# Will this change to a Trainium2 kernel pass its check?

The kernel runs 3 model parts in a row (pythia1b, helium, granmoe) on the 8 cores of one Trainium2 chip. It is written with Tile and Bass and kept as a source tree under src/, which a build step joins into one file. The check builds it, runs it in the instruction-level simulator with the race detector on, and compares the outputs with a reference. The source before the change passes.

## The change

~~~diff
--- a/src/helium/body.py
+++ b/src/helium/body.py
@@ -16,6 +16,7 @@
     k.joined, k.gated = [None] * 7, [None] * 7
     k.act.preload_act_table_set("natural_log_exp_and_others")
     filled = gate_up.together(k, (0, 1, 2))
+    k.g0 = filled
     norm.root(k, 1)
     k.act.preload_act_table_set("silu_and_others")
     gate_up.scale(k, 0, filled)
@@ -26,6 +27,8 @@
             halves = [(slice(96 * n, 96 * n + 96), k.a["piece_b"][:, n, :]) for n in range(2)]
             k.pieces_b = to_rows(k, k.a["own_b"], halves, 1, ("dve", "dve"), k.folded_b)
         gate_up.scale(k, f + 2, filled if f == 0 else gate_up.single(k, f + 2))
+        if f == 1:
+            k.g3 = k.now("pe")
     gate_up.join(k, 4)
     gate_up.join(k, 5)
     gate_up.scale(k, 6, gate_up.single(k, 6))
--- a/src/schedule.py
+++ b/src/schedule.py
@@ -31,32 +31,33 @@
         exchange.all_sent(k)
     store.decoded(k)
 def layer_one(k):
-    exchange.beacon(k, "start")
-    exchange.record(k, 0)
-    k.hold(k.act, k.now("sp"))
     for sp_half, act_half in zip(load.prompt(k, 0), load.prompt(k, 1)):
         k.stream.load(k.sp, *sp_half)
         k.stream.load(k.act, *act_half)
     vectors.load_gains(k)
     vectors.load_small(k)
-    prompt.front(k)
-    exchange.beacon(k, "normed", k.normed[1])
-    exchange.record(k, 1)
-    k.stream.feed(load.projections(k) + load.up(k) + load.out(k), k.normed[1])
+    k.stream.feed(load.projections(k) + load.up(k) + load.out(k))
     vectors.load_rest(k)
     k.stream.feed(g_load.projections(k) + g_load.past(k, "k_past", "k_past"))
+    prompt.front(k)
     prompt.projections(k)
     k.stream.feed(h_load.gate(k) + h_load.up_low(k), k.k_filled)
     prompt.attention_and_up(k)
+    exchange.beacon(k, "kfilled", k.k_filled)
     k.hold(k.pool, k.softmax_done)
     project.clear(k)
     second.up_first_half(k)
+    exchange.beacon(k, "up", k.up_done)
+    k.stream.feed(h_load.up_high(k), k.up_done)
+    exchange.record(k, 0, 1)
     second.down_second_half(k)
     second.turn_keys(k)
+    exchange.beacon(k, "keys", k.keys_read)
+    exchange.record(k, 2)
     k.folded_b = [second.gather_half_b(k, lane) for lane in range(2)][-1]
     prepare.repeat_keys(k)
-    rest = h_load.up_high(k) + h_load.down(k) + g_load.past(k, "v_past", "v_stage") + g_load.output(k)
-    k.stream.feed(rest, arrival(k, "y1"), sent(k, "y1"), k.keys_read)
+    rest = h_load.down(k) + g_load.past(k, "v_past", "v_stage") + g_load.output(k)
+    k.rest = rest
     second.down_early(k, range(0, 8, 2))
     h_body.squares(k, 0)
     second.down_early(k, range(8, 16, 2))
@@ -65,6 +66,11 @@
 def layer_two(k):
     h_body.inputs(k)
     h_body.gate_and_up(k)
+    exchange.beacon(k, "g0", k.g0)
+    exchange.beacon(k, "g3", k.g3)
+    exchange.record(k, 3)
+    k.stream.feed(k.rest, arrival(k, "y1"), sent(k, "y1"), k.keys_read)
+    exchange.record(k, 4)
     exchange.signal(k, "gated", k.gate_up_done)
     prepare.clear_parts(k)
     h_body.down_first(k)
~~~

## Review

The change moves feeds and beacons in src/schedule.py and adds k.g0, k.g3 and k.rest. The first question is what the whole of src/schedule.py looks like before the change and in which order its calls stand.

~~~text
$ cat -n src/schedule.py | sed -n '1,80p'
1	from src.common import consts, exchange, store, vectors
2	from src.common.exchange import arrival, row_transfer, sent
3	from src.granmoe import body as g_body
4	from src.granmoe import finish as g_finish
5	from src.granmoe import load as g_load
6	from src.granmoe import prepare
7	from src.granmoe import project
8	from src.helium import body as h_body
9	from src.helium import load as h_load
10	from src.pythia1b import load, prompt, second
11	def run(k):
12	    with k.open("constants", ends=("pool",)):
13	        consts.emit(k)
14	        prepare.constants(k)
15	    with k.open("stack") as section:
16	        layer_one(k)
17	        layer_two(k)
18	        layer_three(k)
19	        section.finish("x w_v w_q w_k h_a h_m", k.up_done)
20	        section.finish("w_gate h_up_lo h_up_hi", k.gate_up_done)
21	        store.rows_landed(k, section, "rows_b", arrival(k, "part_h1"))
22	        section.finish("rows_early", k.piece_early)
23	        section.finish("rows_h0 rows_h1", *k.pieces_h)
24	    store.prompt_b(k)
25	    for rows, out in (("rows_early", store.prompt_early), ("rows_h0", store.helium_0), ("rows_h1", store.helium_1), ("rows_late", store.prompt_late)):
26	        with k.open(rows) as section:
27	            store.rows_landed(k, section, rows)
28	        out(k)
29	    with k.open("final"):
30	        g_finish.fold(k, 1)
31	        exchange.all_sent(k)
32	    store.decoded(k)
33	def layer_one(k):
34	    exchange.beacon(k, "start")
35	    exchange.record(k, 0)
36	    k.hold(k.act, k.now("sp"))
37	    for sp_half, act_half in zip(load.prompt(k, 0), load.prompt(k, 1)):
38	        k.stream.load(k.sp, *sp_half)
39	        k.stream.load(k.act, *act_half)
40	    vectors.load_gains(k)
41	    vectors.load_small(k)
42	    prompt.front(k)
43	    exchange.beacon(k, "normed", k.normed[1])
44	    exchange.record(k, 1)
45	    k.stream.feed(load.projections(k) + load.up(k) + load.out(k), k.normed[1])
46	    vectors.load_rest(k)
47	    k.stream.feed(g_load.projections(k) + g_load.past(k, "k_past", "k_past"))
48	    prompt.projections(k)
49	    k.stream.feed(h_load.gate(k) + h_load.up_low(k), k.k_filled)
50	    prompt.attention_and_up(k)
51	    k.hold(k.pool, k.softmax_done)
52	    project.clear(k)
53	    second.up_first_half(k)
54	    second.down_second_half(k)
55	    second.turn_keys(k)
56	    k.folded_b = [second.gather_half_b(k, lane) for lane in range(2)][-1]
57	    prepare.repeat_keys(k)
58	    rest = h_load.up_high(k) + h_load.down(k) + g_load.past(k, "v_past", "v_stage") + g_load.output(k)
59	    k.stream.feed(rest, arrival(k, "y1"), sent(k, "y1"), k.keys_read)
60	    second.down_early(k, range(0, 8, 2))
61	    h_body.squares(k, 0)
62	    second.down_early(k, range(8, 16, 2))
63	    second.send_early(k)
64	    h_body.squares(k, 1)
65	def layer_two(k):
66	    h_body.inputs(k)
67	    h_body.gate_and_up(k)
68	    exchange.signal(k, "gated", k.gate_up_done)
69	    prepare.clear_parts(k)
70	    h_body.down_first(k)
71	    gated = arrival(k, "gated")
72	    jobs = [row_transfer(k.a["piece_b"][:, n, :], k.a["rows_b"][:, n]) for n in range(2)]
73	    exchange.to_root(k, [exchange.Job("rows_b", jobs, (*k.pieces_b, gated))])
74	    exchange.gather(k, "x", k.a["send_x"], k.a["recv_x"], k.shared, gated)
75	    h_body.early_rows(k)
76	    g_body.take(h_body.down_lane(k, 0))
77	    h_body.send_lane(k, 0)
78	    exchange.to_root(k, [exchange.Job("rows_early", [row_transfer(k.a["piece_early"], k.a["rows_early"])], (k.piece_early,))])
79	    prepare.sort_values(k)
80	def layer_three(k):
~~~

This look asks which files in src/ define or use the beacon, record, feed and hold functions, and which lines define them.

~~~text
$ grep -rnE 'beacon|record|\.feed\(|def feed|def hold|\.hold\(|k_filled|up_done|keys_read|normed|y1' src
src/schedule.py:19:        section.finish("x w_v w_q w_k h_a h_m", k.up_done)
src/schedule.py:20:        section.finish("w_gate h_up_lo h_up_hi", k.gate_up_done)
src/schedule.py:34:    exchange.beacon(k, "start")
src/schedule.py:35:    exchange.record(k, 0)
src/schedule.py:36:    k.hold(k.act, k.now("sp"))
src/schedule.py:43:    exchange.beacon(k, "normed", k.normed[1])
src/schedule.py:44:    exchange.record(k, 1)
src/schedule.py:45:    k.stream.feed(load.projections(k) + load.up(k) + load.out(k), k.normed[1])
src/schedule.py:47:    k.stream.feed(g_load.projections(k) + g_load.past(k, "k_past", "k_past"))
src/schedule.py:49:    k.stream.feed(h_load.gate(k) + h_load.up_low(k), k.k_filled)
src/schedule.py:51:    k.hold(k.pool, k.softmax_done)
src/schedule.py:59:    k.stream.feed(rest, arrival(k, "y1"), sent(k, "y1"), k.keys_read)
src/schedule.py:68:    exchange.signal(k, "gated", k.gate_up_done)
src/common/kit.py:21:    def hold(self, engine, *marks):
src/common/kit.py:27:        self.hold(getattr(self, engine), mark)
src/common/kit.py:32:        self.hold(self.pe, *self.banks[number].free)
src/common/stream.py:10:        k.hold(queue, *after)
src/common/stream.py:12:            k.hold(queue, slot.now())
src/common/stream.py:16:    def feed(self, loads, *after):
src/common/order.py:63:def hold(k, engine, marks):
src/common/vectors.py:39:    k.hold(k.pe, k.small["gains"].now())
src/common/vectors.py:41:    k.hold(k.act, k.done("pe", _transposed(k, "rows_ln", 8, 8, ln)))
src/common/vectors.py:47:    k.hold(k.pe, k.small["trig"].now(), k.small["biases"].now())
src/common/vectors.py:63:    k.hold(k.act, k.done("pe", last))
src/common/vectors.py:71:    k.hold(k.pool, k.biases_made)
src/common/fold.py:11:    k.hold(k.dve, k.now("dve"))
src/common/fold.py:21:    k.hold(k.pe, *ready)
src/common/fold.py:30:        k.hold(on, turned[-1 if one else m])
src/common/exchange.py:13:    k.hold(k.pool, *after)
src/common/exchange.py:49:        k.hold(k.pool, sent(k, name))
src/common/exchange.py:50:    k.pool.wait_ge(k.beacon_sent, len(k.beacons))
src/common/exchange.py:71:def beacon(k, name, *after):
src/common/exchange.py:72:    sems = [k.tc.alloc_semaphore(f"beacon_{name}_{r}") for r in range(CORES)]
src/common/exchange.py:73:    if not hasattr(k, "beacons"):
src/common/exchange.py:74:        k.beacons, k.beacon_sent = [], k.tc.alloc_semaphore("beacon_sent")
src/common/exchange.py:75:    k.beacons.append(sems)
src/common/exchange.py:83:        k.pool.remote_sem_update(sems[rank], k.beacon_sent, root.pnc, root.rid, mask)
src/common/exchange.py:87:def record(k, *which):
src/common/exchange.py:88:    for sems in [k.beacons[w] for w in which]:
src/common/store.py:5:    k.hold(k.sp, arrival(k, rows), *more)
(135 lines in all)
~~~

The schedule showed the old order, with the start beacon, act hold and normed record at lines 34 to 44, and the grep placed beacon and record in src/common/exchange.py. The question is who waits and who increments in beacon and record.

~~~text
$ cat -n src/common/exchange.py | sed -n '1,80p'
1	from typing import NamedTuple
2	from concourse.libnrt import PhysicalAddress
3	from concourse.replica_groups import get_dma_mask_from_physical, logical_to_physical_core_id
4	from src.common.order import Mark
5	from src.common.shapes import CORES, OWN
6	NODE_CORES, ALL_ENGINES = 128, 16
7	class Port:
8	    def __init__(self, k, name):
9	        self.arrived, self.sent = (k.tc.alloc_semaphore(f"{kind}_{name}") for kind in ("arrived", "sent"))
10	        self.total, self.own = 0, k.pool.remote_dma_broadcast_local_sem_inc
11	def _open(k, name, after):
12	    port = k.ports[name] = Port(k, name)
13	    k.hold(k.pool, *after)
14	    return port
15	def _send(k, name, out, in_, after, **pattern):
16	    port = _open(k, name, after)
17	    inst = k.pool.remote_dma_broadcast_einops(out, in_, port.arrived, port.sent, **pattern)
18	    port.total = inst.ins.remote_sem_inc()
19	class Job(NamedTuple):
20	    name: str
21	    transfers: list
22	    after: tuple
23	    from_root: bool = True
24	def to_root(k, jobs):
25	    ports = [Port(k, job.name) for job in jobs]
26	    for port, job in zip(ports, jobs):
27	        senders = range(0 if job.from_root else 1, CORES)
28	        port.total, port.own = sum(_engines(r) for r in senders) * len(job.transfers), ALL_ENGINES * len(job.transfers)
29	        k.ports[job.name] = port
30	    for arm in k.pool.switch_core_id(n=NODE_CORES):
31	        rank = arm.logical % CORES
32	        root = PhysicalAddress.from_phys(logical_to_physical_core_id(arm.logical - rank))
33	        mask = get_dma_mask_from_physical(arm.pa.phys, root.phys)
34	        assert mask.bit_count() == _engines(rank)
35	        for port, job in zip(ports, jobs):
36	            for mark in job.after:
37	                k.pool.wait_ge(mark.sem, mark.value)
38	            sent = 0
39	            if rank or job.from_root:
40	                for to, source in job.transfers:
41	                    k.pool.remote_dma(to(rank), source, port.arrived, port.sent, root.pnc, root.rid, mask)
42	                    sent += _engines(rank)
43	            if rank:
44	                k.pool.sem_inc(port.arrived, port.total)
45	            if sent < port.own:
46	                k.pool.sem_inc(port.sent, port.own - sent)
47	def all_sent(k):
48	    for name in k.ports:
49	        k.hold(k.pool, sent(k, name))
50	    k.pool.wait_ge(k.beacon_sent, len(k.beacons))
51	def _engines(rank):
52	    return ALL_ENGINES if rank < CORES // 2 else 8
53	def arrival(k, name):
54	    return Mark(k.ports[name].arrived, k.ports[name].total, None)
55	def sent(k, name):
56	    return Mark(k.ports[name].sent, k.ports[name].own, None)
57	def signal(k, name, *after):
58	    port = _open(k, name, after)
59	    inst = k.pool.remote_sem_update_broadcast(port.arrived, port.sent)
60	    port.total = inst.ins.remote_sem_inc()
61	def scatter(k, name, send, recv, *after):
62	    _send(k, name, recv, send, after, rearrange="R p S t -> S p R t")
63	def lane_of(ap, lane):
64	    return ap.rearrange("p (i j) t -> p j i t", j=2)[:, lane]
65	def both_lanes(ap):
66	    return ap.rearrange("p (i j) t -> p i (j t)", j=2)
67	def gather(k, name, mine, every, *after):
68	    _send(k, name, every, mine, after, repeat="R p f -> S p R f")
69	def row_transfer(piece, rows):
70	    return lambda rank: rows[:, rank * OWN : (rank + 1) * OWN], piece
71	def beacon(k, name, *after):
72	    sems = [k.tc.alloc_semaphore(f"beacon_{name}_{r}") for r in range(CORES)]
73	    if not hasattr(k, "beacons"):
74	        k.beacons, k.beacon_sent = [], k.tc.alloc_semaphore("beacon_sent")
75	    k.beacons.append(sems)
76	    for arm in k.pool.switch_core_id(n=NODE_CORES):
77	        rank = arm.logical % CORES
78	        root = PhysicalAddress.from_phys(logical_to_physical_core_id(arm.logical - rank))
79	        mask = get_dma_mask_from_physical(arm.pa.phys, root.phys)
80	        mask &= -mask
~~~

The grep placed feed in src/common/stream.py from line 16. The question is how feed chooses queues and on which marks each load waits.

~~~text
$ cat -n src/common/stream.py | sed -n '1,60p'
1	from src.common.order import Count
2	SLOTS = 8
3	class Stream:
4	    def __init__(self, k):
5	        self.k, self.next = k, 0
6	        self.slots = [Count(k, f"stream_{n}", step=16) for n in range(SLOTS)]
7	    def load(self, queue, name, out, in_, *after):
8	        k, slot = self.k, self.slots[self.next % SLOTS]
9	        self.next += 1
10	        k.hold(queue, *after)
11	        if slot.value:
12	            k.hold(queue, slot.now())
13	        k.loaded[name] = slot.mark(queue.dma_start(out=out, in_=in_))
14	    def marks(self, name):
15	        return [mark for part, mark in self.k.loaded.items() if part.rstrip("0123456789") == name]
16	    def feed(self, loads, *after):
17	        for name, out, in_ in loads:
18	            self.load(self.k.sp, name, out, in_, *after)
~~~

The memory offsets of the tiles are not yet known. The question is which files the tree holds, so that the memory plan can be found.

~~~text
$ wc -l src/*
    1 src/NAME
  206 src/build.py
   64 src/common/arena.py
   30 src/common/consts.py
   91 src/common/exchange.py
   34 src/common/fold.py
   35 src/common/kit.py
   16 src/common/norms.py
   71 src/common/order.py
   12 src/common/shapes.py
   22 src/common/store.py
   18 src/common/stream.py
   72 src/common/vectors.py
    5 src/common/warm.py
   79 src/granmoe/attend.py
   38 src/granmoe/body.py
   14 src/granmoe/config.py
   22 src/granmoe/finish.py
   14 src/granmoe/load.py
   37 src/granmoe/plan.py
   64 src/granmoe/prepare.py
   54 src/granmoe/project.py
   50 src/helium/body.py
    5 src/helium/config.py
   23 src/helium/down.py
   12 src/helium/finish.py
   44 src/helium/gate_up.py
   18 src/helium/load.py
   26 src/helium/norm.py
   25 src/helium/plan.py
   23 src/main.py
   50 src/pythia1b/attend.py
    8 src/pythia1b/config.py
   46 src/pythia1b/finish.py
   20 src/pythia1b/load.py
   46 src/pythia1b/mlp.py
   29 src/pythia1b/norm.py
   60 src/pythia1b/plan.py
   39 src/pythia1b/project.py
   60 src/pythia1b/prompt.py
   14 src/pythia1b/rope.py
   46 src/pythia1b/second.py
   27 src/pythia1b/spread.py
   89 src/schedule.py
 1759 total
~~~

The earlier lines showed that stream.py feed puts every load on k.sp, rotating 8 slots. Hazards named so far are a lost normed[1] wait, beacon waits stuck on an engine, and memory reused early. The question is which queue record waits on.

~~~text
$ cat -n src/common/exchange.py | sed -n '70,91p'
70	    return lambda rank: rows[:, rank * OWN : (rank + 1) * OWN], piece
71	def beacon(k, name, *after):
72	    sems = [k.tc.alloc_semaphore(f"beacon_{name}_{r}") for r in range(CORES)]
73	    if not hasattr(k, "beacons"):
74	        k.beacons, k.beacon_sent = [], k.tc.alloc_semaphore("beacon_sent")
75	    k.beacons.append(sems)
76	    for arm in k.pool.switch_core_id(n=NODE_CORES):
77	        rank = arm.logical % CORES
78	        root = PhysicalAddress.from_phys(logical_to_physical_core_id(arm.logical - rank))
79	        mask = get_dma_mask_from_physical(arm.pa.phys, root.phys)
80	        mask &= -mask
81	        for mark in after:
82	            k.pool.wait_ge(mark.sem, mark.value)
83	        k.pool.remote_sem_update(sems[rank], k.beacon_sent, root.pnc, root.rid, mask)
84	        if rank:
85	            for r in range(CORES):
86	                k.pool.sem_inc(sems[r], 1)
87	def record(k, *which):
88	    for sems in [k.beacons[w] for w in which]:
89	        for r in (4, 0, 1, 5, 2, 6, 3, 7):
90	            k.sp.wait_ge(sems[r], 1)
91	            k.done("sp", k.sp.nop())
~~~

The file list named src/pythia1b/plan.py. The question is where the weights of the first layer and the normed data lie in memory and what shares those bytes.

~~~text
$ cat -n src/pythia1b/plan.py | sed -n '1,60p'
1	from src.common.arena import BF16, F32
2	from src.common.shapes import EARLY, HALF, LATE, OWN, P, T, TILES
3	BUFFERS = [
4	    ("x", "w1", 0, (P, 3, 2048), BF16, "front", "front"),
5	    ("w_v", "w1", 12288, (P, 2, 2048), BF16, "front", "qk"),
6	    ("w_q", "w1", 20480, (P, 2, 2048), BF16, "front", "qk"),
7	    ("w_k", "w1", 28672, (P, 2, 2048), BF16, "front", "qk"),
8	    ("h_a", "w1", 36864, (P, TILES, T), BF16, "front", "qk"),
9	    ("h_m", "w1", 49280, (P, TILES, T), BF16, "front", "up"),
10	    ("w_up", "w2", 0, (P, 2, 8192), BF16, "front", "up"),
11	    ("w_o", "w3", 0, (P, 2, 2048), BF16, "front", "decode"),
12	    ("w_down", "w3", 8192, (P, 8, 2048), BF16, "front", "decode"),
13	    ("hid_b", "act", 0, (P, 8, HALF), BF16, "attend", "down_b"),
14	    ("hid_a", "act", 3072, (P, 8, HALF), BF16, "up", "decode"),
15	    ("q_t", "act", 6144, (P, 2, T), BF16, "qk", "attend"),
16	    ("k_t", "act", 7680, (P, 2, T), BF16, "qk", "attend"),
17	    ("trig_raw", "act", 9216, (48, 2, 8, 32), BF16, "front", "front"),
18	    ("junk", "act", 12288, (P, 2048), BF16, "front", "front"),
19	    ("v_r", "act", 13824, (P, 3, OWN), BF16, "qk", "attend"),
20	    ("probs", "act", 11520, (P, 3, T), BF16, "attend", "attend"),
21	    ("probs_t", "act", 9216, (P, 3, T), BF16, "attend", "attend"),
22	    ("mix_t", "act", 15360, (P, 2, T), BF16, "attend", "decode"),
23	    ("rope_tab", "act", 16896, (64, 2, T), BF16, "front", "attend"),
24	    ("rope_tmp", "act", 18432, (64, 2, T), F32, "attend", "attend"),
25	    ("x_own", "act", 66176, (P, 3, OWN), BF16, "front", "decode"),
26	    ("send_b", "act", 21504, (P, TILES, HALF), BF16, "down_b", "down_a"),
27	    ("recv_b0", "act", 27648, (P, 8, HALF), BF16, "front", "down_a"),
28	    ("recv_b1", "act", 30720, (P, 8, HALF), BF16, "front", "down_a"),
29	    ("recv_y0", "act", 6144, (P, 8, HALF), BF16, "down_b", "decode"),
30	    ("recv_y1", "act", 9216, (P, 8, HALF), BF16, "down_b", "decode"),
31	    ("send_early", "w1", 56832, (P, TILES, EARLY), BF16, "down_b", "hdown"),
32	    ("recv_early", "act", 16896, (P, 8, 2 * EARLY), BF16, "down_b", "hdown"),
33	    ("send_late", "w1", 26624, (P, TILES, LATE), BF16, "hdown", "decode"),
34	    ("recv_late", "w1", 42496, (P, 8, 2 * LATE), BF16, "hdown", "decode"),
35	    ("own_b", "const", 4096, (P, 2, HALF), BF16, "down_b", "decode"),
36	    ("own_early", "const", 4864, (P, 2, EARLY), BF16, "hdown", "decode"),
37	    ("own_late", "const", 5376, (P, 2, LATE), BF16, "decode", "decode"),
38	    ("fold_tmp", "act", 12288, (P, 2, 2 * EARLY), F32, "down_b", "decode"),
39	    ("piece_b", "act", 67712, (96, 2, OWN), BF16, "gate_up", "hdown"),
40	    ("piece_early", "w1", 37376, (P, OWN), BF16, "hdown", "decode"),
41	    ("piece_late", "w1", 37888, (LATE, OWN), BF16, "decode", "decode"),
42	    ("rows_b", "w1", 14336, (96, 2, 2048), BF16, "hdown", "final"),
43	    ("rows_early", "w1", 28672, (P, 2048), BF16, "hdown", "final"),
44	    ("rows_late", "w1", 32768, (LATE, 2048), BF16, "hdown", "final"),
45	    ("gains", "const", 0, (P, 88), F32, "front", "final"),
46	    ("rows_ln", "const", 4096, (8, 1024), BF16, "front", "front"),
47	    ("rows_rms", "const", 6144, (12, OWN), BF16, "front", "front"),
48	    ("rows_qk", "const", 352, (2, OWN), BF16, "front", "front"),
49	    ("rows_up", "act", 18432, (1, 1024), BF16, "front", "front"),
50	    ("rows_out", "act", 20480, (3, OWN), BF16, "front", "front"),
51	    ("bias", "const", 928, (P, 20), F32, "front", "final"),
52	    ("stats", "const", 1024, (P, 2, 4, 6), F32, "front", "front"),
53	    ("moments", "const", 1312, (P, 2, 2), F32, "front", "front"),
54	    ("norm_scale", "const", 1344, (P, 3), F32, "front", "front"),
55	    ("act_sums", "const", 1376, (P, 4), F32, "front", "front"),
56	    ("row_max", "const", 1408, (P, 3, 2), F32, "front", "attend"),
57	    ("row_sum", "const", 1440, (P, 3, 2), F32, "front", "attend"),
58	]
59	GAIN_A, BIAS_A, GAIN_M, BIAS_M, GAIN_H, GAIN_G = 0, 16, 32, 48, 64, 80
60	B_Q, B_K, B_V, B_O, B_DOWN, B_UP, B_OUT = 0, 2, 4, 6, 8, 10, 18
~~~

The file list named src/helium/plan.py. The question is where h_up_hi and the second layer's weights lie and what they overlap.

~~~text
$ cat -n src/helium/plan.py | sed -n '1,25p'
1	from src.common.arena import BF16, F32
2	from src.common.shapes import HALF, OWN, P, TILES
3	from src.helium.config import HIDDEN
4	BUFFERS = [
5	    ("w_gate", "w1", 0, (P, 8, 2 * HIDDEN), BF16, "attend", "gate_up"),
6	    ("h_up_lo", "w1", 28160, (P, 6, 2 * HIDDEN), BF16, "attend", "gate_up"),
7	    ("h_up_hi", "w1", 49280, (P, 2, 2 * HIDDEN), BF16, "down_b", "gate_up"),
8	    ("h_down", "w2", 0, (P, 7, 2048), BF16, "down_b", "hdown"),
9	    ("h_sq", "act", 21504, (P, 2, 8, HALF), BF16, "gate_up", "gate_up"),
10	    ("h_in0", "act", 27648, (P, 8, HALF), BF16, "gate_up", "gate_up"),
11	    ("h_in1", "act", 30720, (P, 8, HALF), BF16, "gate_up", "gate_up"),
12	    ("h_hid", "act", 0, (P, 7, HALF), BF16, "gate_up", "hdown"),
13	    ("h_root", "act", 14336, (P, HALF), F32, "gate_up", "gate_up"),
14	    ("h_tmp0", "act", 33792, (P, 2, HALF), F32, "gate_up", "gate_up"),
15	    ("h_tmp1", "act", 35328, (P, 2, HALF), F32, "gate_up", "gate_up"),
16	    ("send_h", "act", 21504, (P, TILES, HALF), BF16, "hdown", "decode"),
17	    ("send_x", "const", 5632, (P, 192), BF16, "hdown", "decode"),
18	    ("recv_h0", "act", 27648, (P, 8, HALF), BF16, "hdown", "decode"),
19	    ("recv_h1", "act", 30720, (P, 8, HALF), BF16, "hdown", "decode"),
20	    ("recv_x", "w1", 22528, (P, 8, 192), BF16, "hdown", "decode"),
21	    ("own_h", "act", 14336, (P, 2, HALF), BF16, "decode", "decode"),
22	    ("piece_h", "w1", 25600, (96, 2, OWN), BF16, "decode", "decode"),
23	    ("rows_h0", "w1", 0, (96, 2048), BF16, "hdown", "final"),
24	    ("rows_h1", "w1", 4096, (96, 2048), BF16, "hdown", "final"),
25	]
~~~

The file list named src/granmoe/plan.py. The question is where the projections, k_past, v_stage and output weights lie.

~~~text
$ cat -n src/granmoe/plan.py | sed -n '1,37p'
1	from src.common.arena import BF16, F32
2	from src.common.shapes import P
3	from src.granmoe.config import COLUMNS, HEAD, LANES, NEW, PADDED, PAIRS, ROWS, SEQS, TILES
4	SMALL = 8192
5	BUFFERS = [
6	    ("k_past", "act", 36864, (ROWS, SEQS, LANES * HEAD), BF16, "front", "down_b"),
7	    ("v_stage", "act", 36864, (ROWS, SEQS, LANES * HEAD), BF16, "down_a", "decode"),
8	    ("v_past", "w1", 44544, (ROWS, LANES, SEQS * HEAD), BF16, "hdown", "decode"),
9	    ("g_wq", "act", 49152, (P, TILES, 2 * HEAD), BF16, "front", "up"),
10	    ("g_wk", "act", 51200, (P, TILES, HEAD), BF16, "front", "up"),
11	    ("g_wv", "act", 52224, (P, TILES, HEAD), BF16, "front", "up"),
12	    ("f_tmp", "act", 53248, (P, 2, TILES * HEAD), F32, "front", "up"),
13	    ("g_wo", "w2", 28672, (P, 2, 1024), BF16, "down_b", "final"),
14	    ("keys_t", "act", 49152, (P, PAIRS, COLUMNS), BF16, "down_b", "decode"),
15	    ("f_q", "act", 57984, (P, TILES, 2, 2 * HEAD), BF16, "front", "decode"),
16	    ("f_k", "act", 62080, (P, TILES, 2 * HEAD), BF16, "front", "decode"),
17	    ("f_v", "act", 64128, (P, TILES, 2 * HEAD), BF16, "front", "decode"),
18	    ("recv_z", "w1", 38400, (P, 8, 256), BF16, "hdown", "final"),
19	    ("g_trig", "const", 3264, (P, 2, 32), BF16, "front", "final"),
20	    ("parity", "const", 2816, (P, PAIRS, 2, 2), F32, "front", "final"),
21	    ("pick_new", "const", 3008, (NEW + 1, P), BF16, "front", "final"),
22	    ("g_x", "const", 3392, (P, TILES, PADDED), BF16, "up", "decode"),
23	    ("g_sq", "w1", SMALL + 512, (P, TILES, SEQS), BF16, "hdown", "decode"),
24	    ("g_root", "w1", SMALL + 896, (P, SEQS), F32, "hdown", "decode"),
25	    ("g_mask", "w1", SMALL + 992, (P, PAIRS, 2, 2), F32, "hdown", "decode"),
26	    ("g_q", "w1", SMALL + 1184, (P, PAIRS, 2, 2), BF16, "hdown", "decode"),
27	    ("g_ktmp", "w1", SMALL + 1280, (P, PAIRS, 2), F32, "hdown", "decode"),
28	    ("g_v", "w1", SMALL + 1376, (P, SEQS), F32, "hdown", "decode"),
29	    ("g_top", "w1", SMALL + 1472, (P, 2, 48), F32, "hdown", "decode"),
30	    ("g_diff", "w1", SMALL + 1856, (P, LANES, 48), F32, "hdown", "decode"),
31	    ("g_p", "w1", SMALL + 2624, (P, LANES, 48), BF16, "hdown", "decode"),
32	    ("g_tmp", "w1", SMALL + 3008, (P, 3, 48), F32, "hdown", "decode"),
33	    ("g_mix", "const", 3904, (P, 16, 2, 2), BF16, "up", "decode"),
34	    ("g_part", "w1", SMALL + 3584, (P, 256), BF16, "hdown", "final"),
35	    ("g_rows", "w1", SMALL + 4096, (P, 256), F32, "hdown", "final"),
36	    ("g_out", "w1", SMALL + 5120, (P, 256), BF16, "hdown", "final"),
37	]
~~~

The plans placed h_up_hi on the first bytes of h_m (w1 49280), h_down on w_up and v_stage on k_past, and record waits on sp. Hazards to settle are those reuses, readers that look up loads before they are issued, and beacon semaphores. The file list named src/pythia1b/second.py. The question is where up_done, the turning of the keys and the y1 exchange stand.

~~~text
$ cat -n src/pythia1b/second.py | sed -n '1,46p'
1	from src.common import exchange
2	from src.common.exchange import arrival, both_lanes, lane_of
3	from src.common.shapes import EARLY, HALF
4	from src.granmoe import prepare
5	from src.pythia1b import finish, mlp
6	RESIDUAL_BANK = 1
7	KEY_BANKS = (0, 2, 3, 4)
8	EARLY_TOKENS, LATE_TOKENS = slice(0, EARLY), slice(EARLY, HALF)
9	def up_first_half(k):
10	    for f, bank in enumerate((4, 5, 1, 6, 7, 0, 2, 3)):
11	        mlp.gelu(k, f, 0, bank, mlp.up(k, f, 0, bank))
12	    k.up_done = k.now("pe")
13	    for _ in prepare.fold_weights(k):
14	        pass
15	    k.weights_folded = k.now("dve")
16	def down_second_half(k):
17	    for lane in range(2):
18	        for i in range(8):
19	            d = 2 * i + lane
20	            mlp.down_tiles(k, [d], 1, slice(0, HALF), 4 + i % 4, k.a["send_b"][:, d : d + 1, :])
21	        exchange.scatter(k, f"part_b{lane}", lane_of(k.a["send_b"], lane), k.a[f"recv_b{lane}"], k.now("act"))
22	        if lane == 0:
23	            k.opened_b = finish.residual(k, "b", RESIDUAL_BANK)
24	def turn_keys(k):
25	    transposed = [prepare.transpose_keys(k, group, bank) for group, bank in enumerate(KEY_BANKS)]
26	    k.hold(k.dve, k.weights_folded)
27	    k.hold(k.act, k.weights_folded)
28	    for group, bank in enumerate(KEY_BANKS):
29	        prepare.keep_keys(k, group, bank, transposed[group], ("dve", "act")[group % 2])
30	    k.keys_made = (k.now("dve"), k.now("act"))
31	def gather_half_b(k, lane):
32	    folded = finish.fold_b(k, lane, RESIDUAL_BANK, k.opened_b)
33	    exchange.gather(k, f"y{lane}", k.a["own_b"][:, lane, :], k.a[f"recv_y{lane}"], folded, arrival(k, f"part_b{lane}"))
34	    return folded
35	def down_early(k, tiles):
36	    for d in tiles:
37	        mlp.down_tiles(k, [d, d + 1], 0, EARLY_TOKENS, (5, 6, 7, 4)[d // 2 % 4], k.a["send_early"][:, d : d + 2, :])
38	def send_early(k):
39	    exchange.scatter(k, "part_early", both_lanes(k.a["send_early"]), k.a["recv_early"], k.now("act"))
40	def down_late(k, banks):
41	    for n, bank in enumerate(banks):
42	        d = 4 * n
43	        yield from mlp.down_steps(k, range(d, d + 4), 0, LATE_TOKENS, bank, k.a["send_late"][:, d : d + 4, :], step=2)
44	def send_late(k, *after):
45	    exchange.scatter(k, "part_late", both_lanes(k.a["send_late"]), k.a["recv_late"], *after)
46	    k.down_done = k.now("pe")
~~~

The lines of src/common so far did not show each user of load marks and the small counts. The question is which lines of src/ look up loads or small counts, or wait by hand.

~~~text
$ grep -rnE 'loaded|\.marks\(|k\.small|wait_ge|v_stage|h_down' src
src/schedule.py:58:    rest = h_load.up_high(k) + h_load.down(k) + g_load.past(k, "v_past", "v_stage") + g_load.output(k)
src/common/kit.py:16:        self.loaded, self.ports, self.squared = {}, {}, ()
src/common/stream.py:13:        k.loaded[name] = slot.mark(queue.dma_start(out=out, in_=in_))
src/common/stream.py:15:        return [mark for part, mark in self.k.loaded.items() if part.rstrip("0123456789") == name]
src/common/order.py:34:        k.loaded.clear()
src/common/order.py:70:            engine.wait_ge(mark.sem, mark.value)
src/common/vectors.py:18:        k.small["gains"].mark(k.act.dma_start(out=out, in_=in_))
src/common/vectors.py:22:        k.small["trig"].mark(k.sp.dma_start(out=k.a["trig_raw"][:, n], in_=v))
src/common/vectors.py:24:        k.small["biases"].mark(k.sp.dma_start(out=out, in_=in_))
src/common/vectors.py:27:        k.small["rest"].mark(k.sp.dma_start(out=k.a["g_trig"][:, n, :], in_=k.ins["granmoe_" + name].broadcast_to([P, 32])))
src/common/vectors.py:31:    k.small["rest"].mark(k.sp.dma_start(out=k.a["x_own"], in_=own))
src/common/vectors.py:39:    k.hold(k.pe, k.small["gains"].now())
src/common/vectors.py:47:    k.hold(k.pe, k.small["trig"].now(), k.small["biases"].now())
src/common/exchange.py:37:                k.pool.wait_ge(mark.sem, mark.value)
src/common/exchange.py:50:    k.pool.wait_ge(k.beacon_sent, len(k.beacons))
src/common/exchange.py:82:            k.pool.wait_ge(mark.sem, mark.value)
src/common/exchange.py:90:            k.sp.wait_ge(sems[r], 1)
src/pythia1b/norm.py:9:    return k.loaded[f"x{n}_0"], k.loaded[f"x{n}_1"]
src/pythia1b/mlp.py:13:        k.hold(k.pe, k.loaded[f"w_up{d // 4}"], k.h_m_ready[d])
src/pythia1b/mlp.py:30:        k.hold(k.pe, k.loaded[name], ready)
src/pythia1b/project.py:11:    k.hold(k.pe, k.h_a_ready[d], k.loaded[f"w_v{d // 8}"])
src/pythia1b/project.py:18:    k.hold(k.pe, k.loaded[f"{name}{d // 8}"])
src/pythia1b/finish.py:14:    k.hold(k.pe, k.small["rest"].now())
src/granmoe/plan.py:7:    ("v_stage", "act", 36864, (ROWS, SEQS, LANES * HEAD), BF16, "down_a", "decode"),
src/granmoe/prepare.py:16:    k.hold(k.pe, k.loaded["k_past"])
src/granmoe/prepare.py:39:    k.hold(k.dve, k.loaded["v_stage"], k.gate_up_done)
src/granmoe/prepare.py:41:        source = k.a["v_stage"].rearrange("p b (l e) -> p l b e", l=LANES)[:, lane]
src/granmoe/prepare.py:60:    k.hold(k.dve, k.gains_made, k.small["rest"].now(), k.loaded["g_wq"], k.loaded["g_wk"], k.loaded["g_wv"])
src/granmoe/attend.py:69:    k.hold(k.pe, mixed, *k.stream.marks("g_wo"))
src/build.py:83:        """scopes: the local names of the enclosing functions; top: whether n runs when the module is loaded."""
src/build.py:175:    def needs(a, b, seen):  # whether loading a needs b loaded first
src/helium/down.py:10:        k.hold(k.pe, k.loaded[f"h_down{f // 3}"], k.joined[f])
src/helium/down.py:12:        cols = k.a["h_down"][:rows, f, :].rearrange("p (i q j) -> p i j q", i=8, j=2)[:, i, j, :]
src/helium/plan.py:8:    ("h_down", "w2", 0, (P, 7, 2048), BF16, "down_b", "hdown"),
src/helium/load.py:17:    parts = [(f"h_down{n}", k.a["h_down"][:, 3 * n : 3 * n + 3, :], w[384 * n : 384 * n + 384, :].rearrange("(f p) d -> p f d", p=128)) for n in range(2)]
src/helium/load.py:18:    return [*parts, ("h_down2", k.a["h_down"][: tile_rows(last), last, :], w[768:880, :])]
src/helium/gate_up.py:7:        block, load = k.a["w_gate"][:, i, :], k.loaded[f"w_gate{i // 2}"]
src/helium/gate_up.py:9:        block, load = k.a["h_up_lo"][:, i, :], k.loaded[f"h_up_lo{i // 3}"]
src/helium/gate_up.py:11:        block, load = k.a["h_up_hi"][:, i - 6, :], k.loaded["h_up_hi0"]
src/helium/gate_up.py:15:    w, loaded = _weights(k, ("w_gate", "h_up")[which], i, lane, f)
(41 lines in all)
~~~

h_down and v_stage are looked up in down.py line 10 and prepare.py line 39. The earlier lines showed up_done as the last PE mark after the first-half up products. The file list named src/pythia1b/mlp.py. The question is which engines read h_m and w_up, so that up_done can be judged as covering each reader of the bytes under h_up_hi.

~~~text
$ cat -n src/pythia1b/mlp.py | sed -n '1,46p'
1	from src.common.kit import ACT
2	from src.common.shapes import HALF, P, TILES, by_tile
3	from src.pythia1b.config import HID_TILES, LANES
4	from src.pythia1b.plan import B_UP
5	HIDDEN_OF = ("hid_a", "hid_b")
6	def tokens_of(half):
7	    return slice(half * HALF, (half + 1) * HALF)
8	def up(k, f, half, bank):
9	    w = by_tile(k.a["w_up"], LANES)
10	    k.bank(bank)
11	    out = k.a.f32(bank, P, HALF)
12	    for d in range(TILES):
13	        k.hold(k.pe, k.loaded[f"w_up{d // 4}"], k.h_m_ready[d])
14	        cols = w[:, d, :].rearrange("p (q g) -> p g q", g=HID_TILES)[:, f, :]
15	        last = k.pe.matmul(out, cols, k.a["h_m"][:, d, tokens_of(half)], start=d == 0, stop=d == TILES - 1)
16	    return k.done("pe", last)
17	def gelu(k, f, half, bank, filled):
18	    k.hold(k.act, filled)
19	    out, bias = k.a.f32(bank, P, HALF), k.a["bias"][:, B_UP + f : B_UP + f + 1]
20	    hid = k.a[HIDDEN_OF[half]][:, f, :]
21	    k.hid_ready[half, f] = k.done("act", k.act.activation(hid, out, ACT.Gelu_apprx_tanh, bias=bias, scale=1.0))
22	    k.release(bank, k.hid_ready[half, f])
23	def down(k, d, half, tokens, out, start=True):
24	    i, j = divmod(d, 2)
25	    there = slice(half * HALF + tokens.start, half * HALF + tokens.stop)
26	    parts = [("w_o", k.mixed, k.a["w_o"][:, e, :], k.a["mix_t"][:, e, there]) for e in range(2)]
27	    for f in range(HID_TILES):
28	        parts.append((f"w_down{f // 2}", k.hid_ready[half, f], k.a["w_down"][:, f, :], k.a[HIDDEN_OF[half]][:, f, tokens]))
29	    for n, (name, ready, w, moving) in enumerate(parts):
30	        k.hold(k.pe, k.loaded[name], ready)
31	        cols = w.rearrange("p (i q j) -> p i j q", i=8, j=2)[:, i, j, :]
32	        last = k.pe.matmul(out, cols, moving, start=start and n == 0, stop=n == len(parts) - 1, skip_group_check=not start)
33	    return last
34	def down_steps(k, tiles, half, tokens, bank, send, step):
35	    k.bank(bank)
36	    out = k.a.f32(bank, P, len(tiles), tokens.stop - tokens.start)
37	    for n, d in enumerate(tiles):
38	        last = down(k, d, half, tokens, out[:, n, :], start=n == 0)
39	        if n == len(tiles) - 1:
40	            k.hold(k.act, k.done("pe", last))
41	            k.release(bank, k.done("act", k.act.copy(send, out)))
42	        if n % step == step - 1:
43	            yield
44	def down_tiles(k, tiles, half, tokens, bank, send):
45	    for _ in down_steps(k, tiles, half, tokens, bank, send, 1):
46	        pass
~~~

The product in mlp.py reads h_m and w_up on pe. The total of semaphores in use stays open. The question left is whether the changed kernel passes the check.

## Verdict

1. The change drops the start and normed beacons, the act hold and the normed[1] wait, adds five beacons, feeds h_up_hi after up_done and feeds the rest after gate_and_up.
2. Early weight loads: w_v, w_q, w_k lie beside x in w1, w_up in w2, w_o and w_down in w3.
3. h_up_hi starts on h_m's offset 49280. The product at mlp.py line 15 reads h_m on pe, and second.py line 12 sets up_done after the last first-half product. The new feed waits for it.
4. h_down over w_up and v_stage over k_past keep the arrival, sent and keys_read waits. Their lookups, down.py line 10 and prepare.py line 39, are emitted after the moved feed; h_up_hi0 is loaded before gate_up.py line 11.
5. Beacons wait on pool and records on sp, for marks emitted earlier. The root's sp waits for the others, while y0 and y1 go by pool after the keys beacon, whose k_past load stands ahead of every record. No cycle results.
6. beacon_sent is awaited at len(k.beacons).
7. Beacon arrays grow from 16 to 40 semaphores; the total was not counted and stays open, likely harmless. Reuse of remotely written tiles was read only in part. The weightiest risk, h_up_hi over h_m, is closed.

Forecast: passes.

## The check

~~~text
tile_stack_pythia1b_helium_granmoe.py: 42 modules, 1605 lines
Relative error of output 0 in the simulator: 4.123e-03
Relative error of output 1 in the simulator: 4.886e-03
Relative error of output 2 in the simulator: 4.890e-03
1 passed
~~~

## What the pass rests on

The changed kernel passed with errors of at most 4.890e-03, so the early feed of h_up_hi is sound under its present waits. This call takes the up_done argument from that feed in layer_one. The question is whether the check fails without it, and under which name.

The up_done mark is the wait that the change puts ahead of the h_up_hi load on sp. h_up_hi occupies w1 from offset 49280, where h_m starts, and mlp.py line 15 still reads h_m on pe for the first-half up products until second.py line 12. Without the mark the last wait on pe progress that sp has behind it is k_filled, set before all the up products. The load may then overwrite h_m while pe still reads it, so the kernel should fail with a data race or with a read of bytes last written through h_up_hi.

~~~diff
--- a/src/schedule.py
+++ b/src/schedule.py
@@ -48,7 +48,7 @@
     project.clear(k)
     second.up_first_half(k)
     exchange.beacon(k, "up", k.up_done)
-    k.stream.feed(h_load.up_high(k), k.up_done)
+    k.stream.feed(h_load.up_high(k))
     exchange.record(k, 0, 1)
     second.down_second_half(k)
     second.turn_keys(k)
~~~

The check fails. The race detector likely reports a data race between the sp load of h_up_hi and pe matmuls reading h_m; a conflicting-bytes read message on h_m is the other likely form.

~~~text
tile_stack_pythia1b_helium_granmoe.py: 42 modules, 1605 lines
E   concourse.bass_interp.WorkerRaceCondition: Worker process crashed during simulation: 1 (exit code 1), 2 (exit code 1), 3 (exit code 1), 4 (exit code 1), 5 (exit code 1), 6 (exit code 1), 7 (exit code 1), 8 (exit code 1)
E   Worker 1 raised bass_rust.RaceCondition: Single-core race (core 0)
E   WRITE(timed_kernel/h_up_hi_3714) without proper synchronization with prior op READ(timed_kernel/h_m_456) which is PE instruction #437, but this WRITE is only synchronized with PE instructions through #307. The current op is SDMA packets on HWDGE queue of SP (qSPDynamicHW) engines 0,1,2,3,4,5,6,7,8,9,10,11,12,13,14,15 (#41 on engine 0).
E   Prior Instruction I-928 :  PE Matmult wait:S[count_act]>=38 out=[dt.float32@bank0_set:[[512, 128], [1, 192]]] in=[dt.bfloat16@timed_kernel/h_m_456_set+192:[[6144, 128], [1, 192]], dt.bfloat16@timed_kernel/w_up_175_set+7:[[16384, 128], [8, 128]]] start_tensor_calc=True stop_tensor_calc=False tile_size=(128, 128) tile_position=(0, 0)  layer=timed_kernel
E   Current Instruction I-3716 :  SP DMACopy wait:S[stream_7]>=48 out=[dt.bfloat16@timed_kernel/h_up_hi_3714_set:[[3520, 128], [1760, 2], [1, 1760]]] in=[dt.bfloat16@helium_w_up_set+1351680:[[1760, 128], [225280, 2], [1, 1760]]] queue=qSPDynamicHW mode=Copy oob_is_err=True cce_op=AluOpType.bypass single_packet=False ant_dge_precooked=True  update:S[stream_7]+=16 layer=timed_kernel
E   Prior READ AP: PhysicalAccessPattern(ap=[[6144, 128], [1, 192]], offset=192, dtype=dt.bfloat16, dynamic_ap_info=None, memref='timed_kernel/h_m_456', memsetref='timed_kernel/h_m_456_set', shape_register=None, bass_ap=None)
E   Current WRITE AP: PhysicalAccessPattern(ap=[[3520, 128], [1760, 2], [1, 1760]], offset=0, dtype=dt.bfloat16, dynamic_ap_info=None, memref='timed_kernel/h_up_hi_3714', memsetref='timed_kernel/h_up_hi_3714_set', shape_register=None, bass_ap=None)
E   Shadow view of prior READ:501
E   Shadow view of current WRITE:977
E   Prior Instruction Traceback:
E     File "test_sim_stack_pythia1b_helium_granmoe.py", line 1161, in test_tile_stack_pythia1b_helium_granmoe
E       _rtest()
E     File "test_sim_stack_pythia1b_helium_granmoe.py", line 867, in test_tile_stack_pythia1b_helium_granmoe
E       _ret = tile_stack_pythia1b_helium_granmoe_kernel(tc, ins, outs)
E     File "src/main.py:23, in tile_stack_pythia1b_helium_granmoe_kernel
E       schedule__run(k)
E     File "src/schedule.py:16, in schedule__run
E       schedule__layer_one(k)
E     File "src/schedule.py:45, in schedule__layer_one
E       pythia1b_prompt__attention_and_up(k)
E     File "src/pythia1b/prompt.py:57, in pythia1b_prompt__attention_and_up
E       up(7)
E     File "src/pythia1b/prompt.py:36, in up
E       filled[f] = pythia1b_mlp__up(k, f, 1, pythia1b_prompt__UP_BANKS[f])
E     File "src/pythia1b/mlp.py:15, in pythia1b_mlp__up
E       last = k.pe.matmul(out, cols, k.a["h_m"][:, d, pythia1b_mlp__tokens_of(half)], start=d == 0, stop=d == common_shapes__TILES - 1)
E   Current Instruction Traceback:
E     File "test_sim_stack_pythia1b_helium_granmoe.py", line 1161, in test_tile_stack_pythia1b_helium_granmoe
E       _rtest()
E     File "test_sim_stack_pythia1b_helium_granmoe.py", line 867, in test_tile_stack_pythia1b_helium_granmoe
E       _ret = tile_stack_pythia1b_helium_granmoe_kernel(tc, ins, outs)
E     File "src/main.py:23, in tile_stack_pythia1b_helium_granmoe_kernel
E       schedule__run(k)
E     File "src/schedule.py:16, in schedule__run
E       schedule__layer_one(k)
E     File "src/schedule.py:51, in schedule__layer_one
E       k.stream.feed(helium_load__up_high(k))
E     File "src/common/stream.py:18, in feed
E       self.load(self.k.sp, name, out, in_, *after)
E     File "src/common/stream.py:13, in load
E       k.loaded[name] = slot.mark(queue.dma_start(out=out, in_=in_))
E   caused by RuntimeError: in instruction I-3716: OpDebugInfo(OpDebugInfoData { op_name: None, tensorizer_id: None, filename: Some("tile_stack_pythia1b_helium_granmoe.py"), lineno: Some(153), bass_funcname: Some("common_stream__Stream.load"), kernel_name: Some("test_tile_stack_pythia1b_helium_granmoe:timed_kernel"), 
E   (The other workers' errors are in this exception's `raised`, and on stderr.)
1 failed
~~~

## Why

In src/helium/plan.py, h_up_hi starts at w1 offset 49280, where h_m starts in src/pythia1b/plan.py. The matmul at src/pythia1b/mlp.py line 15 reads h_m on pe, and src/pythia1b/second.py line 12 sets up_done after the first-half products. The changed feed holds the h_up_hi load on sp for that mark, and the check passed. With the mark removed, worker 1 raised RaceCondition: the write was synchronized with PE instructions only through #307, while the h_m read, from up(7) in attention_and_up, was #437. The runs do not isolate the other changes, such as the dropped normed[1] wait, the new beacons or the later h_down feed. The h_up_hi load passed with its own marks, those of y1 and keys_read before the change and up_done after it, and raced with h_m's readers when fed without any.

Read before the verdict: src/schedule.py:1-80, src/common/exchange.py:1-80, src/common/stream.py:1-60, src/common/exchange.py:70-91, src/pythia1b/plan.py:1-60, src/helium/plan.py:1-25, src/granmoe/plan.py:1-37, src/pythia1b/second.py:1-46, src/pythia1b/mlp.py:1-46.
